# Will this change to a Trainium2 kernel pass its check?

The kernel runs 3 model parts in a row (commandr, nemotron, minicpmd) on the 8 cores of one Trainium2 chip. It is written with Tile and Bass and kept as a source tree under src/, which a build step joins into one file. The check builds it, runs it in the instruction-level simulator with the race detector on, and compares the outputs with a reference. The source before the change passes.

## The change

~~~diff
--- a/src/commandr/layer.py
+++ b/src/commandr/layer.py
@@ -50,15 +50,17 @@
         pass
     buffers.make_out(k, b)
     b.yT = k.arena.get("c.yT", [P, OWN, TOKENS], BF)
-def hand_over(k, b, own, x_next, mean, filler):
+def hand_over(k, b, own, x_next, norm, filler):
     groups = out.first_half(k, b, (0, 1, 2, 3))
     filler.add(out.rest(k, b, (4, 5)))
     def finish(j, r):
         ps = handover.fold(k, 6 + j % 2, b.recv[j], [b.xT[:, j, 0:HALF]])
         k.nc.scalar.copy(out=own[:, j, :], in_=ps[:])
+        r.gather(x_next[:, :, j, :], own[:, j, :])
         k.nc.gpsimd.tensor_copy(out=b.yT[:, j, 0:HALF], in_=own[:, j, :])
-        r.gather(x_next[:, :, j, :], own[:, j, :])
-    with Round(k, [t[:] for t in b.recv] + [x_next[:]], 6) as r:
+        norm.add(own[:, j, :])
+    mine, everyone = norm.rows_buffers()
+    with Round(k, [t[:] for t in b.recv] + [x_next[:], everyone], 7) as r:
         for j, jobs in enumerate(groups):
             for _, begin, end in jobs:
                 begin()
@@ -67,11 +69,11 @@
             r.scatter(b.recv[j][:], b.part0[j][:])
             if j == 1:
                 finish(0, r)
-        filler.fill(2)
+        filler.fill(3)
         finish(1, r)
         filler.fill(4)
         finish(2, r)
-        mean.add([x_next[:, c, j, :] for j in range(2) for c in range(8)])
+        norm.rows()
+        r.gather_rows(everyone, mine)
         filler.fill(6)
-        mean.add([x_next[:, c, 2, :] for c in range(8)])
 
--- a/src/common/consts.py
+++ b/src/common/consts.py
@@ -11,6 +11,8 @@
     def more(self):
         self.ones = self.k.arena.get("k.ones", [P, P], BF)
         self.k.nc.gpsimd.memset(self.ones[:], 1.0)
+        self.ones32 = self.k.arena.get("k.ones32", [P, P], F32)
+        self.k.nc.gpsimd.memset(self.ones32[:], 1.0)
         self.mask = self.causal()
     def column(self, value):
         if value not in self.columns:
--- a/src/common/exchange.py
+++ b/src/common/exchange.py
@@ -16,6 +16,8 @@
         return self.cc.wait_inc(sem, inc, acquire=[dst])
     def gather(self, dst, src):
         return self._send(dst, src, repeat="R p f -> S p R f")
+    def gather_rows(self, dst, src):
+        return self._send(dst, src, repeat="R p f -> S (R p) f")
     def scatter(self, dst, src):
         return self._send(dst, src, rearrange="R p S f -> S p R f")
 
--- a/src/common/norms.py
+++ b/src/common/norms.py
@@ -1,4 +1,4 @@
-from src.common.hw import ACT, ALU, BF, F32, P
+from src.common.hw import ACT, ALU, CORES, F32, P
 def row_stats(k, name, parts, eps):
     nc = k.nc
     chunk = nc.vector.BN_STATS_FMAX
@@ -26,39 +26,44 @@
     k.nc.scalar.activation(out=out, in_=total, func=ACT.Ln, scale=1.0 / width, bias=bias)
     k.nc.scalar.activation(out=out, in_=out, func=ACT.Exp, scale=-0.5)
 class ColumnNorm:
-    def __init__(self, k, tiles, n, banks, tmp):
-        self.k, self.tiles, self.n, self.left = k, tiles, n, tiles
-        self.mean_bank, self.var_bank = banks
-        self.mean, self.rstd = tmp
-        self.total = k.arena.bank("mean", [P, n], F32, self.mean_bank)
-    def add(self, parts):
-        for part in parts:
-            first, self.left = self.left == self.tiles, self.left - 1
-            self.k.nc.tensor.matmul(self.total[:], lhsT=self.k.consts.ones[:], rhs=part, start=first, stop=self.left == 0)
-    def center(self, x, squares, out, width, eps, groups):
-        nc, n = self.k.nc, self.n
-        total = self.k.arena.bank("var", [P, n], F32, self.var_bank)
-        nc.vector.tensor_scalar(out=self.mean, in0=self.total[:], scalar1=1.0 / width, scalar2=None, op0=ALU.mult)
-        for i, g in enumerate(groups):
-            wide, sq = [P, g.stop - g.start, n], squares[i % 2]
-            nc.vector.tensor_tensor(out=out[:, g, :], in0=x[:, g, :], in1=self.mean.unsqueeze(1).to_broadcast(wide), op=ALU.subtract)
-            nc.scalar.activation(out=sq[:], in_=out[:, g, :], func=ACT.Square)
-            yield
-            for t in range(wide[1]):
-                tile = g.start + t
-                self.k.nc.tensor.matmul(total[:], lhsT=self.k.consts.ones[:], rhs=sq[:, t, :], start=tile == 0, stop=tile == self.tiles - 1)
-        power(self.k, self.rstd, total[:], width, eps)
-    def scale(self, out, gain, bias, groups):
-        nc, n = self.k.nc, self.n
-        for g in groups:
-            wide = [P, g.stop - g.start, n]
-            nc.vector.tensor_tensor(out=out[:, g, :], in0=out[:, g, :], in1=self.rstd.unsqueeze(1).to_broadcast(wide), op=ALU.mult)
-            for t in range(g.start, g.stop):
-                part, by, plus = out[:, t, :], gain[:, t : t + 1], bias[:, t : t + 1]
-                if t % 2:
-                    nc.scalar.activation(out=part, in_=part, func=ACT.Identity, scale=by, bias=plus)
-                else:
-                    nc.vector.tensor_scalar(out=part, in0=part, scalar1=by, scalar2=plus, op0=ALU.mult, op1=ALU.add)
+    def __init__(self, k, name, tiles, n, bank):
+        self.k, self.name, self.tiles, self.n, self.done = k, name, tiles, n, 0
+        self.sums = k.arena.bank("sums", [P, 2, n], F32, bank)
+    def add(self, part):
+        k, i = self.k, self.done
+        self.done += 1
+        last = self.done == self.tiles
+        sq = k.arena.get(f"{self.name}.sq", [P, self.n], F32, part=i * self.n * 4)
+        k.nc.scalar.activation(out=sq[:], in_=part, func=ACT.Square)
+        k.nc.tensor.matmul(self.sums[:, 0, :], lhsT=k.consts.ones[:], rhs=part, start=i == 0, stop=False, skip_group_check=True)
+        k.nc.tensor.matmul(self.sums[:, 1, :], lhsT=k.consts.ones32[:], rhs=sq[:], start=False, stop=last, skip_group_check=True)
+    def rows_buffers(self):
+        self.mine = self.k.arena.get(f"{self.name}.mine", [1, 2, self.n], F32)
+        self.all = self.k.arena.get(f"{self.name}.all", [CORES, 2 * self.n], F32)
+        return self.mine[:].rearrange("p a n -> p (a n)"), self.all[:]
+    def rows(self):
+        self.k.nc.vector.tensor_copy(out=self.mine[:], in_=self.sums[0:1, :, :])
+    def finish(self, bank, mean, rstd, width, eps):
+        k, nc = self.k, self.k.nc
+        total = k.arena.bank("stats", [P, 2, self.n], F32, bank)
+        nc.tensor.matmul(total[:].rearrange("p a n -> p (a n)"), lhsT=k.consts.ones32[0:CORES, :], rhs=self.all[:], start=True, stop=True)
+        nc.vector.tensor_scalar(out=mean, in0=total[:, 0, :], scalar1=1.0 / width, scalar2=None, op0=ALU.mult)
+        nc.vector.tensor_tensor(out=rstd, in0=mean, in1=mean, op=ALU.mult)
+        nc.vector.scalar_tensor_tensor(out=rstd, in0=total[:, 1, :], scalar=1.0 / width, in1=rstd, op0=ALU.mult, op1=ALU.subtract)
+        power(k, rstd, rstd, 1, eps)
+def column_scale(k, x, out, mean, rstd, gain, bias, groups):
+    nc = k.nc
+    n = x.shape[2]
+    for g in groups:
+        wide = [P, g.stop - g.start, n]
+        nc.vector.tensor_tensor(out=out[:, g, :], in0=x[:, g, :], in1=mean.unsqueeze(1).to_broadcast(wide), op=ALU.subtract)
+        nc.vector.tensor_tensor(out=out[:, g, :], in0=out[:, g, :], in1=rstd.unsqueeze(1).to_broadcast(wide), op=ALU.mult)
+        for t in range(g.start, g.stop):
+            part, by, plus = out[:, t, :], gain[:, t : t + 1], bias[:, t : t + 1]
+            if t % 2:
+                nc.scalar.activation(out=part, in_=part, func=ACT.Identity, scale=by, bias=plus)
+            else:
+                nc.vector.tensor_scalar(out=part, in0=part, scalar1=by, scalar2=plus, op0=ALU.mult, op1=ALU.add)
 def column_rms_norm(k, x, work, out, rstd, gain, width, eps, bank):
     _, tiles, n = x.shape
     k.nc.scalar.activation(out=work, in_=x, func=ACT.Square)
--- a/src/common/plan.py
+++ b/src/common/plan.py
@@ -11,5 +11,6 @@
     [(f"k.{name}", 2 * P, "start", "end") for name in ("ident", "ones", "mask", "crot", "nrot", "mrot")]
     + [("k.columns", 32 * 4, "start", "end")],
 )
+SHARED["k.ones32"] = (int(11.5 * KB), 4 * P, "start", "end")
 SHARED["ring"] = (RING * KB, (TOP - RING) * KB, "start", "end")
 
--- a/src/nemotron/layer.py
+++ b/src/nemotron/layer.py
@@ -5,9 +5,8 @@
 from src.common.hw import ALU, BF, CORES, F32, P
 from src.common.vectors import Vectors
 from src.nemotron import attention, mlp, qkv
-from src.nemotron.plan import GROUP
 from src.nemotron.config import D, EPS, HEADS, KT, LATE, NEXT, OWN, TOKENS, TT, UT
-GROUPS = [slice(i, i + GROUP) for i in range(0, KT, GROUP)]
+GROUPS = [slice(i, i + 3) for i in range(0, KT, 3)]
 def spread(tile):
     return [tile[:, 0:32], tile[:, 32:64]]
 def constants(k):
@@ -18,16 +17,15 @@
 def turn_constants(k, b, bank):
     b.columns = b.vectors.turn(bank)
     b.cos, b.sin = b.angles.turn(bank)
-def column_norm(k, banks):
-    return norms.ColumnNorm(k, KT, TOKENS, banks, [k.arena.get(f"n.{v}", [P, TOKENS], F32)[:] for v in ("mean", "rstd")])
-def normalize(k, b, x, norm, which, fill):
+def column_norm(k, bank):
+    return norms.ColumnNorm(k, "n", OWN, TOKENS, bank)
+def normalize(k, b, x, norm, which, bank, fill):
     b.h = k.arena.get({"a": "n.h", "m": "n.h2"}[which], [P, KT, TOKENS], BF)
-    squares = [k.arena.get(f"n.sq{i}", [P, GROUP, TOKENS], BF) for i in range(2)]
+    mean, rstd = (k.arena.get(f"n.{v}", [P, TOKENS], F32)[:] for v in ("mean", "rstd"))
+    norm.finish(bank, mean, rstd, D, EPS)
+    fill(2)
     view = x[:].rearrange("p r j t -> p (r j) t")
-    for _ in norm.center(view, squares, b.h, D, EPS, GROUPS):
-        fill(1)
-    fill(1)
-    norm.scale(b.h, b.columns[f"g_{which}"], b.columns[f"b_{which}"], GROUPS)
+    norms.column_scale(k, view, b.h, mean, rstd, b.columns[f"g_{which}"], b.columns[f"b_{which}"], GROUPS)
 def attend(k, b, fill):
     get = k.arena.get
     b.qraw = get("n.qraw", [P, HEADS, TOKENS], BF)
@@ -35,6 +33,7 @@
     b.qT = get("n.qT", [P, HEADS, TOKENS], BF)
     b.kT = get("n.kT", [P, TOKENS], BF)
     b.v = get("n.v", [P, TT, P], BF)
+    b.vraw = get("n.vraw", [P, TOKENS], BF)
     b.pA = get("n.pA", [P, HEADS, P], BF)
     b.pB = get("n.pB", [P, HEADS, TOKENS], BF)
     b.pTA = get("n.pTA", [P, HEADS, TOKENS], BF)
@@ -46,9 +45,10 @@
     qkv.project(k, b, (0, 1, 2))
     fill(2)
     qkv.rotate(k, b, (3, 6, 7))
+    qkv.turn_values(k, b, 2)
     fill(2)
     attention.run(k, b, ((0, 2), (6, 7), 0), lambda: fill(4))
-def middle(k, b, mean, fill):
+def middle(k, b, norm, fill):
     get = k.arena.get
     b.part = [get(f"n.part{j}", [P, CORES, TOKENS], BF) for j in range(OWN)]
     recv = [get(f"n.recv{j}", [P, CORES, TOKENS], BF) for j in range(OWN)]
@@ -59,9 +59,11 @@
     def finish(j, r):
         ps = handover.fold(k, 6 + j % 2, recv[j], [b.own0[:, j, :]])
         k.nc.scalar.copy(out=send[:, j, :], in_=ps[:])
+        r.gather(b.x1[:, :, j, :], send[:, j, :])
         k.nc.vector.tensor_copy(out=b.own1[:, j, :], in_=ps[:])
-        r.gather(b.x1[:, :, j, :], send[:, j, :])
-    with Round(k, [t[:] for t in recv] + [b.x1[:]], 6) as r:
+        norm.add(send[:, j, :])
+    mine, everyone = norm.rows_buffers()
+    with Round(k, [t[:] for t in recv] + [b.x1[:], everyone], 7) as r:
         for j in range(OWN):
             mlp.project(k, b, j, (0, 1, 2, 3), evac)
             r.scatter(recv[j][:], b.part[j][:])
@@ -71,11 +73,9 @@
         finish(1, r)
         fill(2)
         finish(2, r)
-        mean.add([b.x1[:, c, 0, :] for c in range(8)])
-        fill(2)
-        mean.add([b.x1[:, c, 1, :] for c in range(8)])
-        fill(4)
-        mean.add([b.x1[:, c, 2, :] for c in range(8)])
+        norm.rows()
+        r.gather_rows(everyone, mine)
+        fill(5)
 def feed(k, b, between):
     get = k.arena.get
     b.hid = get("n.hid", [P, UT, TOKENS], BF)
--- a/src/nemotron/plan.py
+++ b/src/nemotron/plan.py
@@ -4,7 +4,6 @@
 ROWS = OWN * TOKENS
 WIDE = KT * TOKENS * 2
 PART = CORES * TOKENS * 2
-GROUP = 6
 BUFFERS = {
     **pack(CONST + 6.5, [("n.columns", 4 * KT * 4, "start", "end"), ("n.cos", TOKENS * 2, "start", "end"), ("n.sin", TOKENS * 2, "start", "end")]),
     **pack(
@@ -28,13 +27,21 @@
             ("n.pB", HEADS * TOKENS * 2, "n.norm1", "n.attn"),
             ("n.pTA", HEADS * TOKENS * 2, "n.norm1", "n.attn"),
             ("n.pTB", HEADS * 64 * 2, "n.norm1", "n.attn"),
+            ("n.vraw", TOKENS * 2, "n.norm1", "n.attn"),
             ("n.soft", 64, "n.norm1", "n.attn"),
             ("n.rtmp", 2 * TOKENS * 4, "n.norm1", "n.attn"),
         ],
     ),
     **pack(LOW + 9, [(f"n.part{j}", PART, "n.proj", "n.proj") for j in range(OWN)]),
     **pack(LOW + 18.75, [("n.mixT", HEADS * TOKENS * 2, "n.norm1", "n.proj")]),
-    **pack(LOW + 20, [(f"n.sq{i}", GROUP * TOKENS * 2, "c.hand", "n.norm2") for i in range(2)]),
+    **pack(
+        LOW + 20,
+        [
+            ("n.sq", OWN * TOKENS * 4, "c.hand", "n.norm2"),
+            ("n.mine", 2 * TOKENS * 4, "c.hand", "n.norm2"),
+            ("n.all", 2 * TOKENS * 4, "c.hand", "n.norm2"),
+        ],
+    ),
     **pack(LOW + 27, [("n.x0", WIDE, "c.out0", "n.norm1")]),
     **pack(LOW + 27, [("n.x1", WIDE, "n.qkv", "n.norm2")]),
     **pack(
@@ -60,6 +67,6 @@
     ),
     **pack(LOW + 18.5, [("n.partB", KT * LATE * 2, "n.up", "n.sum")]),
     **pack(LOW + 53.25, [("n.recvB", KT * LATE * 2, "n.sum", "n.sum")]),
-    **pack(LOW + 39, [(f"n.all{t}", CORES * OWN * P * 2, "n.write", "n.write") for t in range(TT)]),
+    **pack(LOW + 39, [(f"n.out{t}", CORES * OWN * P * 2, "n.write", "n.write") for t in range(TT)]),
 }
 
--- a/src/nemotron/qkv.py
+++ b/src/nemotron/qkv.py
@@ -1,5 +1,5 @@
 from src.common import rope
-from src.common.hw import F32, P
+from src.common.hw import BF, F32, P
 from src.nemotron.config import HEADS, KT, TOKENS, TT
 HALF = KT // 2
 def weight(k, part, kt, cols):
@@ -8,28 +8,26 @@
     nc = k.nc
     low = k.arena.bank("nq", [P, 2, TOKENS], F32, banks[0])
     high = k.arena.bank("nqk", [P, 2, TOKENS], F32, banks[1])
-    val = k.arena.bank("nv", [P, TT, P], F32, banks[2])
-    jobs = [(low, 0, "q", 0), (low, 1, "q", 1), (high, 0, "q", 2), (high, 1, "k", 0)]
+    val = k.arena.bank("nv", [P, TOKENS], F32, banks[2])
+    jobs = [(low[:, 0, :], "q", 0), (low[:, 1, :], "q", 1), (high[:, 0, :], "k", 0), (high[:, 1, :], "q", 2), (val[:], "v", 0)]
     for kt in range(KT):
-        begin, end = kt == 0, kt == KT - 1
-        for ps, i, part, g in jobs:
+        for i, (ps, part, g) in enumerate(jobs):
             nc.tensor.matmul(
-                ps[:, i, :], lhsT=weight(k, part, kt, slice(g * P, (g + 1) * P)), rhs=b.h[:, kt, :],
-                start=begin and i == 0, stop=end and i == 1, skip_group_check=True,
-            )
-        for t in range(TT):
-            rows = min(P, TOKENS - t * P)
-            nc.tensor.matmul(
-                val[0:rows, t, :], lhsT=b.h[:, kt, t * P : t * P + rows], rhs=weight(k, "v", kt, slice(0, P)),
-                start=begin and t == 0, stop=end and t == TT - 1, skip_group_check=True,
+                ps, lhsT=weight(k, part, kt, slice(g * P, (g + 1) * P)), rhs=b.h[:, kt, :],
+                start=kt == 0 and i % 2 == 0, stop=kt == KT - 1 and i != 0 and i != 2, skip_group_check=True,
             )
     k.stream.free(*(f"n.{part}.{i}" for part in "qkv" for i in (0, HALF)))
+    nc.vector.tensor_copy(out=b.kraw[:], in_=high[:, 0, :])
+    nc.scalar.copy(out=b.vraw[:], in_=val[:])
+    nc.vector.tensor_copy(out=b.qraw[:, 2, :], in_=high[:, 1, :])
     nc.scalar.copy(out=b.qraw[:, 0:2, :], in_=low[:])
-    nc.vector.tensor_copy(out=b.kraw[:], in_=high[:, 1, :])
-    nc.vector.tensor_copy(out=b.qraw[:, 2, :], in_=high[:, 0, :])
+def turn_values(k, b, bank):
+    ps = k.arena.bank("nvflip", [P, TT, P], BF, bank)
     for t in range(TT):
         rows = min(P, TOKENS - t * P)
-        nc.scalar.copy(out=b.v[0:rows, t, :], in_=val[0:rows, t, :])
+        k.nc.tensor.transpose(out=ps[0:rows, t, :], in_=b.vraw[:, t * P : t * P + rows], identity=k.consts.ident[:])
+    k.nc.scalar.copy(out=b.v[:, 0, :], in_=ps[:, 0, :])
+    k.nc.scalar.copy(out=b.v[0 : TOKENS - P, 1, :], in_=ps[0 : TOKENS - P, 1, :])
 def rotate(k, b, banks):
     turn = k.consts.nrot
     rope.rotate(k, b.kT[:].unsqueeze(1), b.kraw[:].unsqueeze(1), turn, b.cos[:], b.sin[:], banks[0], b.rtmp[:, 0:1, :])
--- a/src/nemotron/write.py
+++ b/src/nemotron/write.py
@@ -19,7 +19,7 @@
         ps = transpose.blocks(k, "nflip", bank, [b.yT[:, j, t * P : t * P + rows] for j in range(OWN)], rows)
         k.nc.scalar.copy(out=b.ynat[0:rows, t, :, :], in_=ps[:])
 def send(k, b):
-    b.full = [k.arena.get(f"n.all{t}", [P, CORES, OWN * P], BF) for t in range(TT)]
+    b.full = [k.arena.get(f"n.out{t}", [P, CORES, OWN * P], BF) for t in range(TT)]
     root.send(k, [(b.full[t][:], b.ynat[:, t, :, :].rearrange("p j d -> p (j d)")) for t in range(TT)])
 def save(k, b, out, t):
     rows = min(P, TOKENS - t * P)
--- a/src/schedule.py
+++ b/src/schedule.py
@@ -65,15 +65,15 @@
         norms.tables(k)
         n.own0 = k.arena.get("n.own0", [P, OWN, TOKENS], BF)
         n.x0 = k.arena.get("n.x0", [P, CORES, OWN, TOKENS], BF)
-        mean = nemotron.column_norm(k, (0, 1))
-        commandr.hand_over(k, c, n.own0, n.x0, mean, filler)
-        nemotron.normalize(k, n, n.x0, mean, "a", fill)
+        norm = nemotron.column_norm(k, 0)
+        commandr.hand_over(k, c, n.own0, n.x0, norm, filler)
+        nemotron.normalize(k, n, n.x0, norm, "a", 1, fill)
         nemotron.attend(k, n, fill)
-        mean = nemotron.column_norm(k, (2, 3))
-        nemotron.middle(k, n, mean, fill)
+        norm = nemotron.column_norm(k, 2)
+        nemotron.middle(k, n, norm, fill)
         filler.drain()
         c_write.scatter(k, c)
-        nemotron.normalize(k, n, n.x1, mean, "m", fill)
+        nemotron.normalize(k, n, n.x1, norm, "m", 3, fill)
         filler.add(c_write.sums(k, c, (6, 7)) + c_write.flips(k, c, (4, 5)))
         def send():
             filler.drain()
~~~

## Review

The change itself adds tiles n.sq, n.mine, n.all, n.vraw and k.ones32, a row gather and a new bank use. Which files does src/ hold, so that the placement, the exchange and the schedule can be opened?

~~~text
$ wc -l src/*
    1 src/NAME
  206 src/build.py
    5 src/commandr/attention.py
   32 src/commandr/buffers.py
   18 src/commandr/config.py
   27 src/commandr/ffn.py
   76 src/commandr/layer.py
   34 src/commandr/loads.py
   20 src/commandr/norm.py
   46 src/commandr/out.py
   57 src/commandr/plan.py
   35 src/commandr/qkv.py
   15 src/commandr/residual.py
   37 src/commandr/write.py
   42 src/common/arena.py
   40 src/common/consts.py
    8 src/common/evac.py
   20 src/common/exchange.py
   23 src/common/filler.py
   12 src/common/gemm.py
    8 src/common/handover.py
   16 src/common/hw.py
   69 src/common/norms.py
   14 src/common/plan.py
   30 src/common/root.py
   49 src/common/rope.py
   61 src/common/softmax.py
   29 src/common/stages.py
   64 src/common/stream.py
    8 src/common/transpose.py
   20 src/common/vectors.py
    5 src/main.py
   98 src/minicpmd/attention.py
   29 src/minicpmd/cache.py
   23 src/minicpmd/config.py
   34 src/minicpmd/ffn.py
   27 src/minicpmd/final.py
   45 src/minicpmd/layer.py
   35 src/minicpmd/loads.py
   34 src/minicpmd/mix.py
   59 src/minicpmd/plan.py
   62 src/minicpmd/queries.py
   25 src/minicpmd/turn.py
   54 src/nemotron/attention.py
   14 src/nemotron/config.py
   97 src/nemotron/layer.py
   24 src/nemotron/loads.py
   57 src/nemotron/mlp.py
   64 src/nemotron/plan.py
   37 src/nemotron/qkv.py
   27 src/nemotron/write.py
  108 src/schedule.py
   26 src/shards.py
 2106 total
~~~

How does src/common/exchange.py count, send and wait for the gathers of one Round, and what does the number 6 or 7 passed to Round mean?

~~~text
$ cat -n src/common/exchange.py | sed -n '1,70p'
1	from src.common.hw import GROUP
2	class Round:
3	    def __init__(self, k, outs, sends):
4	        self.k, self.used = k, 0
5	        self.guard = k.tc.collective(replica_groups=GROUP, shared_outs=list(outs), sems=sends)
6	    def __enter__(self):
7	        self.cc = self.guard.__enter__()
8	        return self
9	    def __exit__(self, *error):
10	        assert error[0] or self.used == len(self.cc.sems)
11	        return self.guard.__exit__(*error)
12	    def _send(self, dst, src, **form):
13	        sem = self.cc.sems[self.used]
14	        self.used += 1
15	        inc = self.cc.remote_dma_broadcast_einops(dst, src, remote_sem=sem, **form)
16	        return self.cc.wait_inc(sem, inc, acquire=[dst])
17	    def gather(self, dst, src):
18	        return self._send(dst, src, repeat="R p f -> S p R f")
19	    def scatter(self, dst, src):
20	        return self._send(dst, src, rearrange="R p S f -> S p R f")
~~~

src/common/exchange.py line 10 asserts that the sends equal the semaphores of the Round, and lines 12 to 16 call cc.wait_inc with acquire=[dst] after each send. Hazards so far: bank reuse; the row broadcast. Which slots and banks does src/common/arena.py enforce?

~~~text
$ cat -n src/common/arena.py | sed -n '1,42p'
1	from src.common.hw import BANK, KB, width
2	from src.common.stages import INDEX
3	SBUF_BYTES = 207 * KB
4	BANKS = 8
5	def check(plan):
6	    rows = sorted(plan.items(), key=lambda row: row[1][0])
7	    for i, (name, (at, size, first, last)) in enumerate(rows):
8	        assert at % 32 == 0 and 0 <= at and at + size <= SBUF_BYTES, (name, at, size)
9	        assert INDEX[first] <= INDEX[last], name
10	        for other, (at2, _, first2, last2) in rows[i + 1 :]:
11	            if at2 >= at + size:
12	                break
13	            apart = INDEX[last] < INDEX[first2] or INDEX[last2] < INDEX[first]
14	            assert apart, f"{name} and {other} share bytes while both live"
15	class Arena:
16	    def __init__(self, tc, stack, plan):
17	        check(plan)
18	        self.plan = plan
19	        self.taken = set()
20	        self.sbuf = stack.enter_context(tc.sbuf_pool(name="arena", bufs=1))
21	        self.psum = stack.enter_context(tc.psum_pool(name="banks", bufs=1))
22	        self.count = 0
23	    def unique(self, name):
24	        self.count += 1
25	        return f"{name.replace('.', '_')}_{self.count}"
26	    def get(self, name, shape, dtype, part=0):
27	        at, size, _, _ = self.plan[name]
28	        need = width(dtype)
29	        for n in shape[1:]:
30	            need *= n
31	        assert part + need <= size, (name, shape, part + need, size)
32	        return self.at(name, shape, dtype, at + part)
33	    def at(self, name, shape, dtype, offset):
34	        label = self.unique(name)
35	        return self.sbuf.tile(list(shape), dtype, name=label, tag=label, offset=offset)
36	    def bank(self, name, shape, dtype, bank):
37	        need = width(dtype)
38	        for n in shape[1:]:
39	            need *= n
40	        assert bank * BANK + need <= BANKS * BANK, (name, bank, need)
41	        label = self.unique(name)
42	        return self.psum.tile(list(shape), dtype, name=label, tag=label, offset=bank * BANK)
~~~

The new sums tile uses bank 0. Which tiles and engines does the hand-over use before norm.add?

~~~text
$ cat -n src/commandr/layer.py | sed -n '1,76p'
1	from src.commandr import attention, buffers, ffn, loads, norm, out, qkv, residual
2	from src.commandr.config import HALF, KT, OWN, TOKENS, TT
3	from src.common import handover, rope
4	from src.common.exchange import Round
5	from src.common.hw import BF, P
6	from src.common.vectors import Vectors
7	def spread(tile):
8	    pairs = tile.rearrange("t (a b) -> t a b", b=2)
9	    return [pairs[:, :, 0], pairs[:, :, 1]]
10	def start(k):
11	    b = buffers.make(k)
12	    b.vectors = Vectors(k, "c", {"gain": k.ins["commandr_g_a"]})
13	    b.angles = rope.Angles(k, "c", {n: k.ins[f"commandr_{n}"] for n in ("cos", "sin")}, TOKENS, spread)
14	    return b
15	def project(k, b):
16	    b.gain = b.vectors.turn(4)["gain"]
17	    prompt = [[k.stream[f"c.x{tt}.{i}"] for i in range(2)] for tt in range(TT)]
18	    norm.normalize(k, 0, prompt[0])
19	    for tt, x in enumerate(prompt):
20	        proj = qkv.Projection(k, b, tt, ((0, 1), (2, 3))[tt % 2])
21	        flip = lambda i: norm.flip(k, tt, x, b.hT, b.gain, i, 6 + i // norm.STEP % 2)
22	        flip(0)
23	        flip(8)
24	        proj.step(0)
25	        flip(16)
26	        proj.step(8)
27	        flip(24)
28	        k.stream.free(*(f"c.x{tt}.{i}" for i in range(2)))
29	        if tt:
30	            qkv.rotate(k, b, tt - 1, (4, 5))
31	        if tt < TT - 1:
32	            norm.normalize(k, tt + 1, prompt[tt + 1])
33	        proj.step(16)
34	        if tt == 0:
35	            b.cos, b.sin = b.angles.turn(5)
36	        proj.step(24)
37	        proj.evacuate()
38	def feed(k, b, between):
39	    b.xcol = residual.load(k)
40	    chunks = ffn.steps(k, b, ((2, 3), (0, 1)))
41	    next(chunks)
42	    qkv.rotate(k, b, TT - 1, (4, 5))
43	    next(chunks)
44	    for _ in attention.steps(k, b):
45	        next(chunks)
46	    b.xT = k.arena.get("c.xT", [P, OWN, TOKENS], BF)
47	    residual.flip(k, b.xcol, b.xT, 4)
48	    between()
49	    for _ in chunks:
50	        pass
51	    buffers.make_out(k, b)
52	    b.yT = k.arena.get("c.yT", [P, OWN, TOKENS], BF)
53	def hand_over(k, b, own, x_next, mean, filler):
54	    groups = out.first_half(k, b, (0, 1, 2, 3))
55	    filler.add(out.rest(k, b, (4, 5)))
56	    def finish(j, r):
57	        ps = handover.fold(k, 6 + j % 2, b.recv[j], [b.xT[:, j, 0:HALF]])
58	        k.nc.scalar.copy(out=own[:, j, :], in_=ps[:])
59	        k.nc.gpsimd.tensor_copy(out=b.yT[:, j, 0:HALF], in_=own[:, j, :])
60	        r.gather(x_next[:, :, j, :], own[:, j, :])
61	    with Round(k, [t[:] for t in b.recv] + [x_next[:]], 6) as r:
62	        for j, jobs in enumerate(groups):
63	            for _, begin, end in jobs:
64	                begin()
65	                if end:
66	                    end()
67	            r.scatter(b.recv[j][:], b.part0[j][:])
68	            if j == 1:
69	                finish(0, r)
70	        filler.fill(2)
71	        finish(1, r)
72	        filler.fill(4)
73	        finish(2, r)
74	        mean.add([x_next[:, c, j, :] for j in range(2) for c in range(8)])
75	        filler.fill(6)
76	        mean.add([x_next[:, c, 2, :] for c in range(8)])
~~~

The sums tile of the changed norm is put in bank 0 in src/schedule.py, and first_half receives banks 0 to 3. In which order does src/commandr/out.py take those banks, and are they used after the first norm.add?

~~~text
$ cat -n src/commandr/out.py | sed -n '1,46p'
1	from src.commandr.config import BLOCKS, FT, HALF, HEADS, TOKENS
2	from src.common import gemm
3	from src.common.evac import Evacuator
4	from src.common.hw import CORES, F32, P
5	TILE_US = 1.1
6	def operands(k, b, tile, tokens):
7	    c, o = next((c, tile * P - c) for c, cols in BLOCKS if c <= tile * P < c + cols)
8	    w_o, w_down = k.stream[f"c.o.{c}"], k.stream[f"c.down.{c}"]
9	    pairs = [(w_o[:, g, o : o + P], b.mixT[:, g, tokens]) for g in range(HEADS)]
10	    return pairs + [(w_down[:, f, o : o + P], b.hidT[:, f, tokens]) for f in range(FT)]
11	def pair(k, b, parts, out, bank, evac, after=None):
12	    box = []
13	    def job(i):
14	        def start():
15	            if not i:
16	                box.append(k.arena.bank("out", [P, len(parts), HALF], F32, bank))
17	            gemm.accumulate(k, box[0][:, i, :], operands(k, b, *parts[i]))
18	            if i and after:
19	                after()
20	        return TILE_US, start, (lambda: evac.copy(out, box[0][:])) if i else None
21	    return [job(i) for i in range(2)]
22	def first_half(k, b, banks):
23	    evac = Evacuator(k)
24	    tokens = slice(0, HALF)
25	    res = []
26	    for j in range(3):
27	        jobs = []
28	        for i, core in enumerate(range(0, CORES, 2)):
29	            parts = [(core * 3 + j, tokens), ((core + 1) * 3 + j, tokens)]
30	            jobs += pair(k, b, parts, b.part0[j][:, core : core + 2, :], banks[i % len(banks)], evac)
31	        res.append(jobs)
32	    return res
33	def rest(k, b, banks):
34	    evac = Evacuator(k)
35	    free = lambda c: lambda: k.stream.free(f"c.o.{c}", f"c.down.{c}")
36	    jobs = []
37	    halves = [slice(0, HALF), slice(HALF, TOKENS)]
38	    part1 = b.part1[:].rearrange("p s j t -> p (s j) t")
39	    for t in range(0, 24, 2):
40	        after = free((t + 1) // 3 * 384 if t % 6 == 4 else t // 3 * 384) if t % 6 else None
41	        jobs += pair(k, b, [(t, halves[1]), (t + 1, halves[1])], part1[:, t : t + 2, :], banks[t // 2 % 2], evac, after)
42	    for core in range(CORES):
43	        after = free(3072 + core // 4 * 512) if core % 4 == 3 else None
44	        out = b.part3[:, core, :].rearrange("p (a t) -> p a t", a=2)
45	        jobs += pair(k, b, [(24 + core, half) for half in halves], out, banks[core % 2], evac, after)
46	    return jobs
~~~

src/commandr/layer.py lines 61 to 69 show finish(0) inside the loop at j == 1, ahead of group j == 2, whose first pair takes bank 0 (out.py lines 28 to 30); the changed norm.add writes sums in bank 0 from finish(0) on. The sums tile is opened by nemotron.column_norm before hand_over. Which stages stand around it in src/schedule.py?

~~~text
$ cat -n src/schedule.py | sed -n '1,80p'
1	from contextlib import ExitStack
2	from types import SimpleNamespace
3	from src.commandr import layer as commandr
4	from src.commandr import loads as c_loads
5	from src.commandr import write as c_write
6	from src.commandr.config import TT
7	from src.commandr.plan import BUFFERS as COMMANDR
8	from src.common import norms, rope
9	from src.common.arena import Arena
10	from src.common.consts import Consts
11	from src.common.filler import Filler
12	from src.common.hw import BF, CORES, P
13	from src.common.plan import SHARED
14	from src.common.stream import Stream
15	from src.minicpmd import cache
16	from src.minicpmd import layer as minicpmd
17	from src.minicpmd import loads as m_loads
18	from src.minicpmd import queries, turn
19	from src.minicpmd.config import EPS as M_EPS
20	from src.minicpmd.config import SEQ
21	from src.minicpmd.plan import BUFFERS as MINICPMD
22	from src.nemotron import layer as nemotron
23	from src.nemotron import loads as n_loads
24	from src.nemotron import mlp as n_mlp
25	from src.nemotron import write as n_write
26	from src.nemotron.config import EPS, NEXT, OWN, TOKENS
27	from src.nemotron.config import TT as N_TT
28	from src.nemotron.plan import BUFFERS as NEMOTRON
29	def setup(tc, ins, outs, stack):
30	    k = SimpleNamespace(tc=tc, nc=tc.nc, ins=ins, outs=outs)
31	    k.root = tc.nc.sync.partition_id() < 1
32	    k.arena = Arena(tc, stack, {**SHARED, **COMMANDR, **NEMOTRON, **MINICPMD})
33	    at, size, _, _ = k.arena.plan["ring"]
34	    k.stream = Stream(k, at, size)
35	    stack.enter_context(tc.manual_schedule())
36	    k.consts = Consts(k, (EPS, M_EPS))
37	    return k
38	def run(tc, ins, outs):
39	    with ExitStack() as stack:
40	        k = setup(tc, ins, outs, stack)
41	        filler = Filler()
42	        fill = filler.fill
43	        norms.tables(k)
44	        head = c_loads.start(k)
45	        k.stream.push(head[:2])
46	        c = commandr.start(k)
47	        k.stream.push(head[2:])
48	        n, m = nemotron.constants(k), minicpmd.constants(k)
49	        c.angles.widen()
50	        k.consts.more()
51	        k.consts.crot = k.consts.selection("crot", P, rope.interleaved)
52	        k.stream.push(c_loads.ffn(k) + c_loads.out(k))
53	        k.stream.push(n_loads.qkv(k) + n_loads.proj(k) + n_loads.up(k) + n_loads.down(k))
54	        caches = [m_loads.cache(k, s) for s in range(SEQ)]
55	        k.stream.push(m_loads.queries(k) + caches[0] + caches[1] + m_loads.mix(k) + caches[2] + caches[3] + m_loads.ffn(k))
56	        k.pid = k.nc.gpsimd.partition_id()
57	        n.angles.widen()
58	        k.consts.nrot = k.consts.selection("nrot", P, rope.halves(32))
59	        m.turn = turn.make(k, m.tables)
60	        commandr.project(k, c)
61	        def constants():
62	            nemotron.turn_constants(k, n, 5)
63	            minicpmd.turn_constants(k, m, 4)
64	        commandr.feed(k, c, constants)
65	        norms.tables(k)
66	        n.own0 = k.arena.get("n.own0", [P, OWN, TOKENS], BF)
67	        n.x0 = k.arena.get("n.x0", [P, CORES, OWN, TOKENS], BF)
68	        mean = nemotron.column_norm(k, (0, 1))
69	        commandr.hand_over(k, c, n.own0, n.x0, mean, filler)
70	        nemotron.normalize(k, n, n.x0, mean, "a", fill)
71	        nemotron.attend(k, n, fill)
72	        mean = nemotron.column_norm(k, (2, 3))
73	        nemotron.middle(k, n, mean, fill)
74	        filler.drain()
75	        c_write.scatter(k, c)
76	        nemotron.normalize(k, n, n.x1, mean, "m", fill)
77	        filler.add(c_write.sums(k, c, (6, 7)) + c_write.flips(k, c, (4, 5)))
78	        def send():
79	            filler.drain()
80	            c_write.send(k, c)
~~~

src/common/arena.py lines 36 to 42 place bank tiles by offset without a stage check, so the plan does not guard bank 0 against sums and out. Which pages in docs/ say what happens when tiles at one offset have interleaved uses under manual_schedule?

~~~text
$ grep -rnE 'manual_schedule|overlap|release|deadlock|offset=' docs
(library or docs, not printed)
~~~

The grep pointed to docs/trainium-docs/programming-models/02-tile.md lines 48 to 54, on hand-placed tiles and the waits Tile adds for them; the sums tile and the out tile are such a pair in bank 0. What is promised when an older tile on the same bytes is used again after the younger one was written?

~~~text
$ cat -n docs/trainium-docs/programming-models/02-tile.md | sed -n '26,100p'
(library or docs, not printed)
~~~

02-tile.md answered: a tile's first write waits for the last use of tiles written earlier on its bytes, PSUM by bank; such a wait on later work can stop the compile. In the hand-over, filler jobs use the banks of out.rest, 4 and 5. What does manual_schedule in 02-tile.md say of each engine's order?

~~~text
$ grep -rnE 'manual_schedule|program order|Deadlock detected|priority' docs/trainium-docs/programming-models/02-tile.md
(library or docs, not printed)
~~~

Which engine do the out matmuls in src/common/gemm.py run on, the same nc.tensor as the sums matmuls of the change?

~~~text
$ cat -n src/common/gemm.py | sed -n '1,12p'
1	from src.common.hw import F32, P
2	def accumulate(k, out, pairs):
3	    last = len(pairs) - 1
4	    for i, (w, x) in enumerate(pairs):
5	        k.nc.tensor.matmul(out, lhsT=w, rhs=x, start=i == 0, stop=i == last)
6	def rows_of_tiles(k, name, tiles, n, banks, pairs, evacuate):
7	    for step, i in enumerate(range(0, len(tiles), 2)):
8	        two = tiles[i : i + 2]
9	        out = k.arena.bank(name, [P, len(two), n], F32, banks[step % len(banks)])
10	        for j, tile in enumerate(two):
11	            accumulate(k, out[:, j, :], pairs(tile))
12	        evacuate(out, two)
~~~

The second norm puts sums in bank 2 and stats in bank 3 while the middle runs mlp.project with banks (0, 1, 2, 3). In which order does src/nemotron/layer.py mix those groups with its finish calls?

~~~text
$ cat -n src/nemotron/layer.py | sed -n '30,97p'
30	    norm.scale(b.h, b.columns[f"g_{which}"], b.columns[f"b_{which}"], GROUPS)
31	def attend(k, b, fill):
32	    get = k.arena.get
33	    b.qraw = get("n.qraw", [P, HEADS, TOKENS], BF)
34	    b.kraw = get("n.kraw", [P, TOKENS], BF)
35	    b.qT = get("n.qT", [P, HEADS, TOKENS], BF)
36	    b.kT = get("n.kT", [P, TOKENS], BF)
37	    b.v = get("n.v", [P, TT, P], BF)
38	    b.pA = get("n.pA", [P, HEADS, P], BF)
39	    b.pB = get("n.pB", [P, HEADS, TOKENS], BF)
40	    b.pTA = get("n.pTA", [P, HEADS, TOKENS], BF)
41	    b.pTB = get("n.pTB", [P, HEADS, TOKENS - P], BF)
42	    b.rtmp = get("n.rtmp", [P, 2, TOKENS], F32)
43	    soft = get("n.soft", [P, 2, 2, HEADS], F32)
44	    b.soft = soft[:].rearrange("p u a h -> p u a h")
45	    b.mixT = get("n.mixT", [P, HEADS, TOKENS], BF)
46	    qkv.project(k, b, (0, 1, 2))
47	    fill(2)
48	    qkv.rotate(k, b, (3, 6, 7))
49	    fill(2)
50	    attention.run(k, b, ((0, 2), (6, 7), 0), lambda: fill(4))
51	def middle(k, b, mean, fill):
52	    get = k.arena.get
53	    b.part = [get(f"n.part{j}", [P, CORES, TOKENS], BF) for j in range(OWN)]
54	    recv = [get(f"n.recv{j}", [P, CORES, TOKENS], BF) for j in range(OWN)]
55	    b.own1 = get("n.own1", [P, OWN, TOKENS], F32)
56	    send = get("n.send", [P, OWN, TOKENS], BF)
57	    b.x1 = get("n.x1", [P, CORES, OWN, TOKENS], BF)
58	    evac = Evacuator(k)
59	    def finish(j, r):
60	        ps = handover.fold(k, 6 + j % 2, recv[j], [b.own0[:, j, :]])
61	        k.nc.scalar.copy(out=send[:, j, :], in_=ps[:])
62	        k.nc.vector.tensor_copy(out=b.own1[:, j, :], in_=ps[:])
63	        r.gather(b.x1[:, :, j, :], send[:, j, :])
64	    with Round(k, [t[:] for t in recv] + [b.x1[:]], 6) as r:
65	        for j in range(OWN):
66	            mlp.project(k, b, j, (0, 1, 2, 3), evac)
67	            r.scatter(recv[j][:], b.part[j][:])
68	        fill(2)
69	        finish(0, r)
70	        fill(2)
71	        finish(1, r)
72	        fill(2)
73	        finish(2, r)
74	        mean.add([b.x1[:, c, 0, :] for c in range(8)])
75	        fill(2)
76	        mean.add([b.x1[:, c, 1, :] for c in range(8)])
77	        fill(4)
78	        mean.add([b.x1[:, c, 2, :] for c in range(8)])
79	def feed(k, b, between):
80	    get = k.arena.get
81	    b.hid = get("n.hid", [P, UT, TOKENS], BF)
82	    b.partA = get("n.partA", [P, KT, NEXT], BF)
83	    b.partB = get("n.partB", [P, CORES, OWN, LATE], BF)
84	    b.yT = get("n.yT", [P, OWN, TOKENS], BF)
85	    mlp.up(k, b, (0, 1, 2, 3), between)
86	    mlp.down_first(k, b, (0, 1))
87	def hand_over(k, b, x_next, first, fill):
88	    recv = k.arena.get("n.recvA", [P, CORES, OWN * NEXT], BF)
89	    b.next = k.arena.get("n.next", [P, OWN, NEXT], BF)
90	    with Round(k, [recv[:], x_next], 2) as r:
91	        r.scatter(recv[:], b.partA[:].rearrange("p (s j) t -> p s (j t)", s=CORES))
92	        first()
93	        fill(5)
94	        ps = handover.fold(k, 4, recv)
95	        k.nc.vector.tensor_tensor(out=b.next[:], in0=ps[:].rearrange("p (j t) -> p j t", t=NEXT), in1=b.own1[:, :, 0:NEXT], op=ALU.add)
96	        r.gather(x_next, b.next[:].rearrange("p j t -> p (j t)"))
97	    k.nc.gpsimd.tensor_copy(out=b.yT[:, :, 0:NEXT], in_=b.next[:])
~~~

The bank argument of mlp.project is (0, 1, 2, 3) in layer.py. Which of these banks does each call of src/nemotron/mlp.py take, and does it take bank 2, the bank of the second sums tile?

~~~text
$ cat -n src/nemotron/mlp.py | sed -n '1,57p'
1	from src.common import gemm
2	from src.common.evac import Evacuator
3	from src.common.hw import ALU, CORES, F32, P
4	from src.nemotron.config import D, HEADS, KT, LATE, NEXT, OWN, TOKENS, UT
5	from src.nemotron.loads import OUT_COLS, UP_COLS
6	def up(k, b, banks, between):
7	    half = KT // 2
8	    def pairs(m):
9	        c, o = m * P // UP_COLS * UP_COLS, m * P % UP_COLS
10	        return [(k.stream[f"n.up.{c}.{kt // half * half}"][:, kt % half, o : o + P], b.h[:, kt, :]) for kt in range(KT)]
11	    def evacuate(ps, two):
12	        out = b.hid[:, two[0] : two[0] + len(two), :]
13	        k.nc.vector.tensor_scalar(out=out, in0=ps[:], scalar1=0.0, scalar2=None, op0=ALU.max)
14	        k.nc.vector.tensor_tensor(out=out, in0=out, in1=out, op=ALU.mult)
15	        for c in {m * P // UP_COLS * UP_COLS for m in two if (m + 1) * P % UP_COLS == 0}:
16	            k.stream.free(*(f"n.up.{c}.{i}" for i in (0, half)))
17	        if two[-1] == 3:
18	            between()
19	    gemm.rows_of_tiles(k, "nup", range(UT), TOKENS, banks, pairs, evacuate)
20	def operands(k, name, tile, moving):
21	    c, o = tile * P // OUT_COLS * OUT_COLS, tile * P % OUT_COLS
22	    w = k.stream[f"n.{name}.{c}"]
23	    return [(w[:, i, o : o + P], x) for i, x in enumerate(moving)]
24	def project(k, b, j, banks, evac):
25	    moving = [b.mixT[:, g, :] for g in range(HEADS)]
26	    for i, core in enumerate(range(0, CORES, 2)):
27	        ps = k.arena.bank("nproj", [P, 2, TOKENS], F32, banks[i % len(banks)])
28	        for s in range(2):
29	            gemm.accumulate(k, ps[:, s, :], operands(k, "o", (core + s) * 3 + j, moving))
30	        evac.copy(b.part[j][:, core : core + 2, :], ps[:])
31	    if j == OWN - 1:
32	        k.stream.free(*(f"n.o.{c}" for c in range(0, D, OUT_COLS)))
33	def down_first(k, b, banks):
34	    moving = [b.hid[:, f, 0:NEXT] for f in range(UT)]
35	    half = KT // 2
36	    evac = Evacuator(k)
37	    for i in range(2):
38	        ps = k.arena.bank("ndown", [P, half, NEXT], F32, banks[i])
39	        for t in range(half):
40	            gemm.accumulate(k, ps[:, t, :], operands(k, "down", i * half + t, moving))
41	        evac.copy(b.partA[:, i * half : (i + 1) * half, :], ps[:])
42	def down_rest(k, b, banks):
43	    moving = [b.hid[:, f, NEXT:TOKENS] for f in range(UT)]
44	    evac = Evacuator(k)
45	    def job(core, j, box):
46	        def start():
47	            if not j:
48	                box.append(k.arena.bank("ndown", [P, OWN, LATE], F32, banks[core % len(banks)]))
49	            gemm.accumulate(k, box[0][:, j, :], operands(k, "down", core * OWN + j, moving))
50	            if j == OWN - 1:
51	                k.stream.free(f"n.down.{core * OUT_COLS}")
52	        return 0.75, start, (lambda: evac.copy(b.partB[:, core, :, :], box[0][:])) if j == OWN - 1 else None
53	    jobs = []
54	    for core in range(CORES):
55	        box = []
56	        jobs += [job(core, j, box) for j in range(OWN)]
57	    return jobs
~~~

Both matmul writers are nc.tensor; 02-tile.md lines 184 and 206 keep the written order per engine and stop the compile on a slot freed later on the same engine. In middle, finish comes after all three mlp.project calls, so bank 2 is clear there. Does the build find the bank 0 cycle in hand_over?

## Verdict

1. The change moves the norm's matmuls from after finish(2) into finish(j), as norm.add writing the sums tile in bank 0 (schedule.py passes bank 0).
2. Before: mean.add stood behind all groups (commandr/layer.py 74 to 76), so the bank 0 out tiles were finished before the mean tile was first written.
3. Now finish(0) runs at j == 1 (lines 68, 69) and writes sums. Group j == 2 follows: out.py lines 28 to 30 give its first pair banks[0] = 0, a new out tile (line 16). Its first matmul on nc.tensor (gemm.py line 5) must wait for the last use of sums (02-tile.md line 48). Those uses are the adds of finish(1) and finish(2), later on nc.tensor, and norm.rows. schedule.py line 35 sets manual_schedule, which keeps the written order (lines 184, 206). The wait is circular: deadlock. This weighs most.
4. Second norm, bank 2: nemotron/layer.py lines 65 to 73 put finish after the three mlp.project calls; those tiles do not interleave.
5. Sends: three scatters, three gathers, one row gather match 7. The layout of gather_rows and the rounding of the sums were not checked: open, behind the deadlock.

Forecast: deadlock.

## The check

~~~text
tile_stack_commandr_nemotron_minicpmd.py: 51 modules, 1969 lines
E   concourse.bass_interp.DeadlockException: Deadlock detected!
E   Tile n_v_12_223_2524 (needed by I-9258, InstRemoteWaitInc from src/common/stream.py:29) is waiting for a slot of tag 'n_v_12_223' (without tag= or offset=, a tile's tag is its name) of pool 'arena' (bufs=1); live tiles on the bytes of that tag's free slots: c_o_0_109_1304.
E   Tile out_215_2361 (needed by I-2362, InstMatmult from src/common/gemm.py:5) is waiting for a slot of tag 'out_215' (without tag= or offset=, a tile's tag is its name) of pool 'banks' (bufs=1); live tiles on the bytes of that tag's free slots: sums_202_2141.
E   If tiles on the same bytes must be live at the same time, give one of them other bytes, for example with offset= or a larger ring window.
Core 0 deadlocked waiting for tile slot n_v_12_223_2524 (space=SB, bytes=393216, tag=Some("n_v_12_223_arena_97")) in I-9258
Core 0 deadlocked waiting for tile slot out_215_2361 (space=PSUM, bytes=262144, tag=Some("out_215_banks_100")) in I-2362
(cores stuck: [0]; every core's waits and its program are in check.log)
1 failed
~~~

## Finding the cause

The check gave a deadlock and names out_215 in bank memory held by sums_202, so the cycle in bank 0 was found; the wait of n_v_12 on c_o_0 stands beside it. In the hand-over of src/commandr/layer.py, fold uses banks 6 and 7, out.rest 4 and 5. Does the kernel pass once first_half stays off bank 0?

The build names tile out_215, needed by a matmul of src/common/gemm.py line 5, which waits for the bank held by sums_202. schedule.py gives the first norm bank 0. The change made finish(j) in src/commandr/layer.py call norm.add, and finish(0) runs at j == 1, before the jobs of group j == 2. The first pair of those jobs takes banks[0] = 0 (out.py lines 28 to 30), so its first matmul waits for the last use of sums, but norm.add of finish(1) and finish(2) comes later on nc.tensor, whose written order manual_schedule keeps. The stream tile n_v_12 waits for c_o_0; c.o.0 is freed in the jobs of out.rest, which run in the fills behind that matmul, so this wait likely only follows from the first.

~~~diff
--- a/src/commandr/layer.py
+++ b/src/commandr/layer.py
@@ -51,7 +51,7 @@
     buffers.make_out(k, b)
     b.yT = k.arena.get("c.yT", [P, OWN, TOKENS], BF)
 def hand_over(k, b, own, x_next, norm, filler):
-    groups = out.first_half(k, b, (0, 1, 2, 3))
+    groups = out.first_half(k, b, (1, 2, 3))
     filler.add(out.rest(k, b, (4, 5)))
     def finish(j, r):
         ps = handover.fold(k, 6 + j % 2, b.recv[j], [b.xT[:, j, 0:HALF]])
~~~

The out tiles of the three groups now rotate over banks 1, 2 and 3, with out.rest on 4 and 5 and fold on 6 and 7, so sums keeps bank 0 alone until norm.rows. The build likely schedules the kernel and the check likely passes; the row gather is the less certain part.

~~~text
tile_stack_commandr_nemotron_minicpmd.py: 51 modules, 1969 lines
Relative error of output 0 in the simulator: 4.578e-03
Relative error of output 1 in the simulator: 8.330e-03
Relative error of output 2 in the simulator: 8.889e-03
1 passed
~~~

## Why

finish(j) in src/commandr/layer.py now calls norm.add, which accumulates into sums in bank 0. finish(0) runs at j == 1; group j == 2 then takes a new out tile in bank 0. By 02-tile.md, the first write of a tile placed with offset= waits for the last use of tiles written earlier on its bytes; the adds of finish(1) and finish(2) are written behind that matmul on nc.tensor, in manual_schedule without engines=, which keeps each engine's written order. The build deadlocked, naming out_215 and sums_202. With first_half on banks 1, 2 and 3, the check passed; n_v_12's wait on c_o_0, which no run isolates, went too.

In these runs the hand-over failed with an out tile first written in bank 0 between the accumulator's first and last use, and held with none.

Read before the verdict: src/common/exchange.py:1-70, src/common/arena.py:1-42, src/commandr/layer.py:1-76, src/commandr/out.py:1-46, src/schedule.py:1-80, docs/trainium-docs/programming-models/02-tile.md:26-100, src/common/gemm.py:1-12, src/nemotron/layer.py:30-97, src/nemotron/mlp.py:1-57.
